# Will this change to a Trainium2 kernel pass its check?

The kernel runs 3 model parts in a row (aimv2, helium, llama1b) on the 8 cores of one Trainium2 chip. It is written with Tile and Bass and kept as a source tree under src/, which a build step joins into one file. The check builds it, runs it in the instruction-level simulator with the race detector on, and compares the outputs with a reference. The source before the change passes.

## The change

~~~diff
--- a/src/common/stream.py
+++ b/src/common/stream.py
@@ -1,4 +1,4 @@
-RING = 12
+RING = 24
 class Stream:
     def __init__(self, tc):
         self.tc, self.nc = tc, tc.nc
--- a/src/helium/loads.py
+++ b/src/helium/loads.py
@@ -6,15 +6,15 @@
     loads = []
     for w, at, n, name in ((wq, 0, HEADS * P, "q"), (wkv, 0, P, "k"), (wkv, PAIR * P, P, "v")):
         src = k.ins[f"helium_w_{name}"][first : first + 1024, :].rearrange("(p m u) c -> p m (u c)", p=P, u=PAIR)
-        loads.append((w, w[:, :, at : at + PAIR * n], src))
+        loads.append([(w, w[:, :, at + i : at + i + P], src[:, :, i : i + P]) for i in range(0, PAIR * n, P)])
     return loads
 def angles(k, b):
     return [(raw, raw[:], k.ins[name][:, :].rearrange("(p t) c -> p t c", p=P)) for raw, name in ((b.cosn, "helium_cos"), (b.sinn, "helium_sin"))]
 def load_front(k, b, after):
     low, high = rows(k, b, 0), rows(k, b, 1)
-    k.stream.load("load_helium", [*angles(k, b), low[0], high[0], *low[1:]], after=after)
+    k.stream.load("load_helium", [*angles(k, b), *low[0], *high[0], *low[1], *low[2]], after=after)
 def load_rest(k, b, after):
-    k.stream.load("load_helium_r", rows(k, b, 1)[1:], after=after)
+    k.stream.load("load_helium_r", sum(rows(k, b, 1)[1:], []), after=after)
 def load_back(k, b, after):
     src = k.ins["helium_w_o"][:, :].rearrange("(k p) c -> p k c", p=P)
     k.stream.load("load_helium_o", pieces(b.wo, b.wo[:], src, 8), after=after)
~~~

## Review

The diff raises RING from 12 to 24 in src/common/stream.py and cuts the helium q, k and v weight loads into P-wide column pieces. This look reads the whole stream file from that hunk: what does RING bound, and how does each load take a queue and a semaphore?

~~~text
$ cat -n src/common/stream.py | sed -n '1,70p'
1	RING = 12
2	class Stream:
3	    def __init__(self, tc):
4	        self.tc, self.nc = tc, tc.nc
5	        self.ring = [tc.alloc_semaphore(f"load{i}") for i in range(RING)]
6	        self.next = 0
7	    def load(self, name, loads, queue="sync", after=(), cap=None):
8	        done, count, engine = {}, {}, getattr(self.nc, queue)
9	        with self.tc.tile_critical(name=name, done=done):
10	            if after:
11	                engine.keepalive_nop([engine.lower_ap(t[:]) for t in after])
12	                done[self.ring[self.next % RING], 16] = [t[:] for t in after]
13	            for tensor, dst, src in loads:
14	                i = self.next % RING
15	                self.next += 1
16	                count[i] = count.get(i, 0) + 16
17	                engine.dma_start(dst, src, **({"max_dma_last_dim": cap} if cap else {})).then_inc(self.ring[i], 16)
18	                done.setdefault((self.ring[i], count[i]), []).append(tensor[:])
19	def pieces(tensor, dst, src, step):
20	    n = dst.shape[1]
21	    return [(tensor, dst[:, i : min(i + step, n)], src[:, i : min(i + step, n)]) for i in range(0, n, step)]
~~~

The ring is RING semaphores from alloc_semaphore, taken in turn across load calls; each transfer adds 16 and done keys pair a semaphore with a count that restarts per call (lines 5 to 18). From those names: where else in src/ are semaphores allocated, and what uses the ring or its stream?

~~~text
$ grep -rnE 'alloc_semaphore|RING|\.ring|Stream\(|stream\.load|tile_critical|semaphore|sem_clear' src
src/aimv2/loads.py:10:    k.stream.load("load_gains", [gains.load(k, "entry"), gains.load(k, "first")], queue="scalar")
src/aimv2/loads.py:11:    k.stream.load("load_entry", rows + weights)
src/aimv2/loads.py:18:    k.stream.load("load_mlp", [
src/common/core.py:12:        self.stream = Stream(tc)
src/common/stream.py:1:RING = 12
src/common/stream.py:5:        self.ring = [tc.alloc_semaphore(f"load{i}") for i in range(RING)]
src/common/stream.py:9:        with self.tc.tile_critical(name=name, done=done):
src/common/stream.py:12:                done[self.ring[self.next % RING], 16] = [t[:] for t in after]
src/common/stream.py:14:                i = self.next % RING
src/common/stream.py:17:                engine.dma_start(dst, src, **({"max_dma_last_dim": cap} if cap else {})).then_inc(self.ring[i], 16)
src/common/stream.py:18:                done.setdefault((self.ring[i], count[i]), []).append(tensor[:])
src/common/lanes.py:16:        self.engine, self.sem = engine, tc.alloc_semaphore(name)
src/common/lanes.py:50:        with self.tc.tile_critical(name=name, done=done):
src/llama1b/loads.py:8:    k.stream.load("load_cache", [both[i] for i in halves], after=after)
src/llama1b/loads.py:12:    k.stream.load("load_llama1b", [(c.wq, c.wq[:], together(k.ins["llama1b_w_q"][:, :]))], after=after, cap=1024)
src/llama1b/loads.py:14:    k.stream.load("load_llama1b_a", [(c.angles, c.angles[:, i, :], k.ins[f"llama1b_{name}"][0:1, :]) for i, name in enumerate(("cos", "sin"))])
src/llama1b/loads.py:17:    k.stream.load("load_llama1b", loads, after=after, cap=512)
src/llama1b/loads.py:20:    k.stream.load("load_llama1b_o", pieces(c.wo, c.wo[:], src, 8), after=after)
src/helium/loads.py:15:    k.stream.load("load_helium", [*angles(k, b), low[0], high[0], *low[1:]], after=after)
src/helium/loads.py:17:    k.stream.load("load_helium_r", rows(k, b, 1)[1:], after=after)
src/helium/loads.py:20:    k.stream.load("load_helium_o", pieces(b.wo, b.wo[:], src, 8), after=after)
~~~

Semaphores are allocated at stream.py line 5 and lanes.py line 16; stream.load has callers in aimv2, llama1b and helium. This look reads the helium hunk's file whole: how many transfers does each call hold now, and over which columns, given HEADS, P and PAIR?

~~~text
$ cat -n src/helium/loads.py | sed -n '1,30p'
1	from src.common.stream import pieces
2	from src.common.types import P
3	from src.helium.config import HEADS, PAIR
4	def rows(k, b, half):
5	    (wq, wkv), first = ((b.wq, b.wkv), 0) if half == 0 else ((b.tq, b.tkv), 1024)
6	    loads = []
7	    for w, at, n, name in ((wq, 0, HEADS * P, "q"), (wkv, 0, P, "k"), (wkv, PAIR * P, P, "v")):
8	        src = k.ins[f"helium_w_{name}"][first : first + 1024, :].rearrange("(p m u) c -> p m (u c)", p=P, u=PAIR)
9	        loads.append((w, w[:, :, at : at + PAIR * n], src))
10	    return loads
11	def angles(k, b):
12	    return [(raw, raw[:], k.ins[name][:, :].rearrange("(p t) c -> p t c", p=P)) for raw, name in ((b.cosn, "helium_cos"), (b.sinn, "helium_sin"))]
13	def load_front(k, b, after):
14	    low, high = rows(k, b, 0), rows(k, b, 1)
15	    k.stream.load("load_helium", [*angles(k, b), low[0], high[0], *low[1:]], after=after)
16	def load_rest(k, b, after):
17	    k.stream.load("load_helium_r", rows(k, b, 1)[1:], after=after)
18	def load_back(k, b, after):
19	    src = k.ins["helium_w_o"][:, :].rearrange("(k p) c -> p k c", p=P)
20	    k.stream.load("load_helium_o", pieces(b.wo, b.wo[:], src, 8), after=after)
~~~

lanes.py line 16 and stream.py line 5 both call alloc_semaphore, and the larger RING asks for twelve more. In lib/concourse: where are alloc_semaphore and tile_critical defined?

~~~text
$ grep -rnE 'def alloc_semaphore|def tile_critical|def free_semaphore|num_semaphores|NUM_SEMAPHORES|[Oo]ut of semaphores' lib/concourse
(library or docs, not printed)
~~~

From the diff, load_front and load_rest of helium issue the cut pieces. Over src/: where are the loads written, and where are they called?

~~~text
$ grep -rnE 'load_front|load_rest|load_back|load_helium|Lane\(|load_cache|load_mlp|load_entry|^(P|HEADS|PAIR) =|semaphor|wait' src
src/aimv2/norm.py:16:    lane.wait(p.at["turned", t])
src/aimv2/norm.py:23:    k.act.wait(p.at.get(("squared", t - 2)))
src/aimv2/norm.py:27:    k.pool.wait(*(p.at["squared", t] for t in range(TILES)))
src/aimv2/norm.py:29:    k.pool.wait(n)
src/aimv2/norm.py:38:    dve.wait(n)
src/aimv2/norm.py:40:    dve.wait(n)
src/aimv2/norm.py:48:        k.pe.wait(p.at["spread", i])
src/aimv2/norm.py:52:    k.act.wait(n)
src/aimv2/project.py:12:    k.dve.wait(n)
src/aimv2/plan.py:24:HEADS = {
src/aimv2/fold.py:11:    k.dve.wait(n)
src/aimv2/fold.py:28:    lane.wait(p.at["rows", t])
src/aimv2/fold.py:39:    k.pe.wait(p.at["folded", t])
src/aimv2/fold.py:42:    k.act.wait(n)
src/aimv2/attention.py:7:    k.pe.wait(p.at["q", t], p.at["k"])
src/aimv2/attention.py:27:    k.act.wait(n)
src/aimv2/mlp_down.py:8:        k.pe.wait(p.at["turned", t, j])
src/aimv2/mlp_down.py:16:                lane.wait(k.pe.add(inst))
src/aimv2/mlp_up.py:24:        k.pe.wait(p.at.get(("gained", id(w), j)))
src/aimv2/mlp_up.py:33:    k.dve.wait(p.at["rooted", t])
src/aimv2/mlp_up.py:40:    k.act.wait(p.at["multiplied", t, 0], p.at["rooted", t])
src/aimv2/mlp_up.py:44:    k.dve.wait(n)
src/aimv2/mlp_up.py:52:    k.dve.wait(p.at["multiplied", t, 1], p.at["gated", t], p.at["halved", t])
src/aimv2/mlp_up.py:65:        k.pe.wait(p.at["hidden", t, j])
src/aimv2/mlp_up.py:67:        k.act.wait(n)
src/aimv2/loads.py:4:def load_entry(k, p):
src/aimv2/loads.py:11:    k.stream.load("load_entry", rows + weights)
src/aimv2/loads.py:16:def load_mlp(k, p):
src/aimv2/loads.py:18:    k.stream.load("load_mlp", [
src/aimv2/qkv.py:28:        pe.wait(p.at["gained", i])
src/aimv2/qkv.py:38:        pe.wait(p.at["gained v", i])
src/aimv2/qkv.py:46:    k.dve.wait(p.at["asked"], p.at["tabled"])
src/aimv2/qkv.py:53:    k.dve.wait(p.at["keyed"], p.at["tabled"])
src/aimv2/qkv.py:58:    k.act.wait(p.at["valued"])
src/schedule.py:48:        (a_loads.load_entry, a),
src/schedule.py:51:        (a_loads.load_mlp, a), (a_loads.load_own, a), (h_project.load_own, b), (l_loads.load_angles, c),
src/schedule.py:78:        (project, a, 3), (send_x1, a, 3), (send_mix, a, 0), (h_loads.load_front, b, [a.x1s[3]]), gain(act, a.wu, range(2, 4)), (warm, 7, 1),
src/schedule.py:81:        (turn, a, 1), (down, a, 1, dve, act), (send_down, a, 1), (h_loads.load_rest, b, [a.dns[1]]),
src/schedule.py:97:        (sq, a, b, 0, act), (h_loads.load_back, b, [a.zR[0]]), (l_loads.load_queries, c, [a.zR[0]]),
src/schedule.py:105:        (h_project.run, a, b, 0), (l_loads.load_front, c, [b.mixb[0]]), (l_enter.send, b, c), (l_qkv.tables, c, 4),
(128 lines in all)
~~~

The cut listing shows load calls in src/schedule.py at lines 48, 51 and 78 to 105, among its 128 lines. Hazard one: pieces past RING put two increments in flight on one semaphore. How large are P, PAIR and HEADS here?

~~~text
$ grep -rnE '(^|[ ,])(P|PAIR|HEADS|TILES|D)\b.* = |\.(wq|wkv|tq|tkv) =|"(wq|wkv|tq|tkv|cosn|sinn)"' src
src/aimv2/config.py:2:TILES = TOKENS // 128
src/aimv2/plan.py:24:HEADS = {
src/common/types.py:8:P = 128
src/llama1b/config.py:1:SEQS, WIDTH, HEAD, HEADS, PAST = 16, 2048, 64, 4, 512
src/llama1b/config.py:3:TILES = PAST // 128
src/llama1b/plan.py:10:FRONT_A = {"wq": ([P, KT, HEADS * HEAD], BF16)}
src/llama1b/plan.py:11:FRONT_B = {"wkv": ([P, 2, KT, HEAD], BF16)}
src/helium/config.py:1:TOKENS, HEAD, HEADS = 384, 128, 2
src/helium/config.py:2:TILES = TOKENS // 128
src/helium/config.py:4:PAIR = 2
src/helium/plan.py:6:    "wq": ([P, KT // PAIR, PAIR * HEADS * P], BF16),
src/helium/plan.py:7:    "wkv": ([P, KT // PAIR, PAIR * 2 * P], BF16),
src/helium/plan.py:8:    "tq": ([P, KT // PAIR, PAIR * HEADS * P], BF16),
src/helium/plan.py:9:    "tkv": ([P, KT // PAIR, PAIR * 2 * P], BF16),
src/helium/plan.py:13:    "cosn": ([P, TILES, 64], BF16),
src/helium/plan.py:14:    "sinn": ([P, TILES, 64], BF16),
src/helium/weights.py:31:            b.at["added", part, PAIR * m + u] = n
~~~

The grep in lib/concourse pointed to tile_rust.pyi lines 734, 751 and 849. This look reads the definition of tile_critical at 849: what does a done entry wait for, who clears the semaphore, and what becomes of two increments in flight on one semaphore?

~~~text
$ cat -n lib/concourse/tile_rust.pyi | sed -n '849,925p'
(library or docs, not printed)
~~~

The grep over src/ put load_front of helium at src/schedule.py line 78 and load_rest at line 81. This look reads the schedule around them: which loads stand before and after on the stream, and which tiles does each wait on through its after list?

~~~text
$ cat -n src/schedule.py | sed -n '44,108p'
44	def enter(k, a, b, c):
45	    dve = k.dve
46	    turn, copy, squares = a_norm.turn, a_norm.copy, a_norm.squares
47	    return [
48	        (a_loads.load_entry, a),
49	        (consts.first,), (warm, 7, 3), CUT,
50	        (consts.rest,), (h_weights.constants, b), CUT,
51	        (a_loads.load_mlp, a), (a_loads.load_own, a), (h_project.load_own, b), (l_loads.load_angles, c),
52	        (warm, 7, 6), (turn, a, 0), (copy, a, 0, dve), (squares, a, 0), (warm, 7, 1), CUT,
53	        (gains.turn, 7, 1), (warm, 7, 1), CUT,
54	        (turn, a, 1), (copy, a, 1, dve), (squares, a, 1), (turn, a, 2), (copy, a, 2, dve), (squares, a, 2), (warm, 7, 1),
55	        (turn, a, 3), (copy, a, 3, dve), (squares, a, 3), (warm, 7, 4), (a_norm.roots, a),
56	    ]
57	def aimv2(k, a, b, c):
58	    act, dve = k.act, k.dve
59	    scores, exponents, copy, mix, send_mix = a_att.scores, a_att.exponents, a_att.copy, a_att.mix, a_att.send
60	    divide, weights = a_att.divide, a_att.weights
61	    project, send_x1 = a_project.run, a_project.send
62	    gain = lambda lane, w, tiles: (a_up.gains, a, lane, w, tiles)
63	    scale = lambda lane, half, part, tiles: (h_weights.scale, b, lane, half, part, tiles)
64	    sq, up, sums, roots = a_up.squares, a_up.products, a_up.sums, a_up.roots
65	    halve, activate, multiply, turn, down, send_down = a_up.halve, a_up.activate, a_up.multiply, a_up.turn, a_down.run, a_down.send
66	    queries, keys, values = a_qkv.copy_queries, a_qkv.copy_keys, a_qkv.copy_values
67	    return [
68	        (a_qkv.gains_qk, a), (a_qkv.gains_v, a), (a_norm.diagonals, a), (a_qkv.products_qk, a),
69	        (a_qkv.products_v, a, range(6)), (queries, a, 1, 1), (keys, a), (queries, a, 2, 2),
70	        (scores, a, 1), (a_qkv.products_v, a, (6, 7)), (scores, a, 2), (scores, a, 3), (exponents, a, 1), (values, a),
71	        (queries, a, 0, 1), (scores, a, 0), (exponents, a, 2),
72	        (warm, 4, 2), (divide, a, 1), (weights, a, 1), (exponents, a, 3), (warm, 5, 2), (copy, a, 1, dve), (mix, a, 1), (send_mix, a, 1),
73	        (divide, a, 2), (weights, a, 2), (warm, 6, 1), (copy, a, 2, act), (exponents, a, 0), (mix, a, 2), (send_mix, a, 2),
74	        (divide, a, 3), (weights, a, 3), (warm, 5, 2), (copy, a, 3, dve), (mix, a, 3), (send_mix, a, 3),
75	        (divide, a, 0), gain(dve, a.wg, range(1)), (warm, 4, 1),
76	        (project, a, 1), (send_x1, a, 1), (weights, a, 0), (copy, a, 0, act), gain(dve, a.wg, range(1, 5)), (gains.turn, 4, 2), (mix, a, 0), (warm, 7, 3),
77	        (project, a, 2), (send_x1, a, 2), gain(dve, a.wg, range(5, 8)), gain(act, a.wu, range(2)),
78	        (project, a, 3), (send_x1, a, 3), (send_mix, a, 0), (h_loads.load_front, b, [a.x1s[3]]), gain(act, a.wu, range(2, 4)), (warm, 7, 1),
79	        (sq, a, 1, dve), gain(dve, a.wu, range(4, 8)),
80	        (up, a, 1, 0, range(4)), (sums, a, 1), (roots, a, 1), (up, a, 1, 0, range(4, 8)), (halve, a, 1), (activate, a, 1), (up, a, 1, 1), (multiply, a, 1), (warm, 7, 1),
81	        (turn, a, 1), (down, a, 1, dve, act), (send_down, a, 1), (h_loads.load_rest, b, [a.dns[1]]),
82	        (sq, a, 2, dve), (up, a, 2, 0), (h_weights.twice, b), (sums, a, 2), (roots, a, 2), scale(dve, 0, 0, range(4)), (halve, a, 2), (activate, a, 2),
83	        (up, a, 2, 1), (sq, a, 3, act), scale(dve, 0, 0, range(4, 8)), (multiply, a, 2), (h_weights.angles, b, (4, 5)), (warm, 2, 3), (turn, a, 2),
84	        scale(act, 1, 0, range(4)), (warm, 2, 4),
85	        (a_fold.run, a, 1), (a_fold.send, a, 1), scale(dve, 0, 1, range(8)), (project, a, 0), scale(act, 1, 0, range(4, 8)), (down, a, 2, act, act),
86	        (send_down, a, 2), (h_weights.add_up, b, 0), (up, a, 3, 0), (sums, a, 3), (roots, a, 3), scale(dve, 1, 1, range(8)),
87	        (h_weights.add_up, b, 1), (halve, a, 3), (activate, a, 3), (up, a, 3, 1), (send_x1, a, 0), (multiply, a, 3), (warm, 7, 1),
88	    ]
89	def helium(k, a, b, c):
90	    act, dve = k.act, k.dve
91	    scores, exponents, divide, weights, keys = h_att.scores, h_att.exponents, h_att.divide, h_att.weights, l_cache.steps(k, c)
92	    up, turn, down, send_down, fold, send_z = a_up.products, a_up.turn, a_down.run, a_down.send, a_fold.run, a_fold.send
93	    sq, products, sums, roots, rounded, spread = h_norm.squares, h_qkv.products, h_norm.sums, h_norm.roots, h_qkv.rounded, h_norm.spread
94	    swap, values, table, rotate = h_qkv.swap, h_qkv.values, h_norm.table, h_qkv.rotate
95	    mix = lambda t, h: [(h_att.mix, b, t, h), (h_att.send, b, t, h)]
96	    return [
97	        (sq, a, b, 0, act), (h_loads.load_back, b, [a.zR[0]]), (l_loads.load_queries, c, [a.zR[0]]),
98	        (products, a, b, 0, 0), (rounded, b, 0, 0), (sums, b, 0), (roots, b, 0), (products, a, b, 0, 1), (swap, b, 0, 0),
99	        (products, a, b, 0, 2), (rounded, b, 0, 1), (rotate, b, 0, 0), (swap, b, 0, 1), (values, b, 0), (spread, b, 0), (table, b, 0), (rotate, b, 0, 1),
100	        (warm, 4, 4),
101	        (scores, b, 0, 0), (scores, b, 0, 1), (exponents, b, 0, 0), (exponents, b, 0, 1), (warm, 5, 5),
102	        (divide, b, 0, 0), (divide, b, 0, 1), (weights, b, 0, 0, dve), (weights, b, 0, 1, act), (warm, 5, 1), *mix(0, 0), *mix(0, 1), (fold, a, 2), (send_z, a, 2), (turn, a, 3),
103	        (down, a, 3, dve, act), (a_up.squares, a, 0, act), (up, a, 0, 0), (a_up.sums, a, 0), (a_up.roots, a, 0), (a_up.halve, a, 0), (a_up.activate, a, 0),
104	        (send_down, a, 3),
105	        (h_project.run, a, b, 0), (l_loads.load_front, c, [b.mixb[0]]), (l_enter.send, b, c), (l_qkv.tables, c, 4),
106	        (sq, a, b, 1, dve), (products, a, b, 1, 0), (rounded, b, 1, 0), (sums, b, 1), (roots, b, 1),
107	        (products, a, b, 1, 1), (swap, b, 1, 0), (products, a, b, 1, 2), (rounded, b, 1, 1), (rotate, b, 1, 0), (swap, b, 1, 1), (values, b, 1),
108	        (spread, b, 1), (table, b, 1), (rotate, b, 1, 1), (fold, a, 3), (send_z, a, 3),
~~~

PAIR and HEADS are 2 and P is 128, so q has 512/128 = 4 pieces, k and v 256/128 = 2 each; load_front has 2+4+4+2+2 = 14, load_rest 2+2 = 4, both below 24. The stub at 849 was silent on clears. What do the pages say of done, reuse and semaphore numbers?

~~~text
$ grep -rnE 'done=|`done`|out of semaphores|alloc_semaphore|[0-9]+ (hardware )?semaphores|semaphores? (are|is) (reset|cleared|reused|shared)|(in flight|outstanding).*(DMA|queue|descriptor)|keepalive_nop' docs
(library or docs, not printed)
~~~

The pages give 256 hardware semaphores per core, and docs/trainium-docs/engines/05-dma-engines.md line 152 warns about two transfers in flight on one semaphore; done= is described in docs/trainium-docs/programming-models/02-tile.md. Does Tile itself order a section that reuses a semaphore against the earlier section?

~~~text
$ cat -n docs/trainium-docs/programming-models/02-tile.md | sed -n '134,174p'
(library or docs, not printed)
~~~

The pages settled cross-section reuse, and the number of semaphores held by the kernel is still open beside the 256 on the core, of which some are reserved. In 02-tile.md: how many does Tile keep for its own DMA completions?

~~~text
$ grep -rnE 'completion semaphores|(runs?|ran|running) out of|num_.*sem|semaphore ids|[0-9]+ semaphores|256|64 waits|one wait|waits? per instruction' docs/trainium-docs/programming-models/02-tile.md
(library or docs, not printed)
~~~

By the page's defaults, Tile has eight completion semaphores for sync and scalar DMAs together, eight for gpsimd DMAs, and four that collective sends share with collective signals going by DMA. The number of kernel semaphores therefore stays open. Does the changed kernel pass?

## Verdict

1. The change raises RING from 12 to 24 and cuts the q, k and v weight transfers into pieces of P = 128 columns.
2. Coverage: src/helium/config.py gives HEADS = 2 and PAIR = 2, so q covers 512 columns in 4 pieces, k and v 256 columns in 2 each. Destination offset at + i and source offset i advance together, so the bytes written are the same and disjoint.
3. Two transfers in flight on one semaphore can be a semaphore race, if a wait can be met by the increments of either. load_front now holds 2 + 4 + 4 + 2 + 2 = 14 transfers, above the old 12 but below 24; load_rest holds 2 + 2 = 4. In both, each transfer has its own semaphore and value 16. This is the risk that weighs most, and the larger RING closes it.
4. Across sections, the Tile page says of a semaphore listed in done= that its values are counted from the section's entry, and that Tile holds back an increment until the section before has its full count; increments from other cores are not held back. Reuse stays ordered, and that wait is on transfers issued earlier, so a cycle is unlikely.
5. Readers: stream.py line 18 lists the tile under each piece's key, and the page says such a tile is finished when all keys are reached. The after tile shares the first transfer's key (line 12), as before.
6. Open: twelve more semaphores against the 256 on the core, of which some are reserved. The allocation at lanes.py line 16 was not counted, and Tile's default sets are 8 + 8 + 4. Exhaustion is unlikely. The kernel likely passes.

Forecast: passes.

## The check

~~~text
tile_stack_aimv2_helium_llama1b.py: 45 modules, 1744 lines
Relative error of output 0 in the simulator: 3.684e-03
Relative error of output 1 in the simulator: 6.046e-03
Relative error of output 2 in the simulator: 7.658e-03
1 passed
~~~

## What the pass rests on

The changed kernel passed, so twelve more semaphores did not exhaust the supply. load_front holds 14 transfers in one section, the largest of those counted, and within this section the body has no wait between them. Does the check catch two transfers in flight on one semaphore when RING is 12 again and the pieces stay?

RING = 24 gives each of the 14 transfers of load_front (2 + 4 + 4 + 2 + 2) a semaphore of its own within the section. With RING = 12, transfers 13 and 14, the two v pieces of b.wkv, take the semaphores of transfers 1 and 2, the cosine and sine tables, with values 32 beside 16. Nothing in the body waits between them, so increments of both transfers can meet the wait for 16. The kernel should fail with a semaphore race.

~~~diff
--- a/src/common/stream.py
+++ b/src/common/stream.py
@@ -1,4 +1,4 @@
-RING = 24
+RING = 12
 class Stream:
     def __init__(self, tc):
         self.tc, self.nc = tc, tc.nc
~~~

The race detector likely raises SemaphoreRace on one of the load semaphores, whose value 16 can be reached by increments of the angle transfer and of the v piece together.

~~~text
tile_stack_aimv2_helium_llama1b.py: 45 modules, 1744 lines
E   concourse.bass_interp.WorkerRaceCondition: Worker process crashed during simulation: 1 (exit code 1), 2 (exit code 1), 3 (exit code 1), 4 (exit code 1), 5 (exit code 1), 6 (exit code 1), 7 (exit code 1), 8 (exit code 1)
E   Worker 1 raised bass_rust.SemaphoreRace: Pool (I-5636) waits for semaphore $114 load9 >= 32, which can be met by SP (I-925) (incremented it to 32) and also by SP (I-937) (incremented it to 48): on hardware the wait may pass after either.
E   (The other workers' errors are in this exception's `raised`, and on stderr.)
1 failed
~~~

## Why

The changed kernel passed with RING = 24 in src/common/stream.py: load_front in src/helium/loads.py issues 14 transfers in one section, each on a semaphore of its own. With RING back at 12 and the pieces kept, transfers 13 and 14 take the semaphores of transfers 1 and 2, with no wait between them in the body. That run ended in SemaphoreRace: Pool's wait for load9 >= 32 could be met by SP's I-925 (to 32) or I-937 (to 48). The message names neither section nor tile; that the pair is the first and thirteenth transfers of load_front is likely, not isolated.

In these versions load_front's section held with 6 transfers on 12 semaphores and with 14 on 24, while the kernel with 14 on 12 failed.

Read before the verdict: src/common/stream.py:1-70, src/helium/loads.py:1-30, lib/concourse/tile_rust.pyi:849-925, src/schedule.py:44-108, docs/trainium-docs/programming-models/02-tile.md:134-174.
